# Will this change to a Trainium2 kernel pass its check?

The kernel runs 3 model parts in a row (fnetl, yuan, dsdec) on the 8 cores of one Trainium2 chip. It is written with Tile and Bass and kept as a source tree under src/, which a build step joins into one file. The check builds it, runs it in the instruction-level simulator with the race detector on, and compares the outputs with a reference. The source before the change passes.

## The change

~~~diff
--- a/src/dsdec/plan.py
+++ b/src/dsdec/plan.py
@@ -8,7 +8,7 @@
 def bufs():
     def b(name, shape, dtype, born, dies, landing=False, on=""):
         return Buf("d." + name, shape, dtype, STEP[born], STEP[dies], landing, on)
-    late = ("att", "sum"), ("o", "mlp"), ("o", "query")
+    late = ("mlp", "mlp"), ("mlp", "query"), ("mlp", "query")
     cache = []
     for i, (load, turn) in enumerate(late):
         cache += [
@@ -19,10 +19,10 @@
         ]
     return cache + [
         b("wq", (P, 16, HEADS * 192), BF16, "att", "query"),
-        b("wkv", (P, 16, KV), BF16, "sum", "query"),
-        b("uk", (P, CC, HEADS * P), BF16, "att", "sum"),
-        b("ukT", (P, HEADS, LAT), BF16, "sum", "query"),
-        b("uv", (P, CC, HEADS * P), BF16, "sum", "mix"),
+        b("wkv", (P, 16, KV), BF16, "att", "query"),
+        b("uk", (P, CC, HEADS * P), BF16, "att", "mlp"),
+        b("ukT", (P, HEADS, LAT), BF16, "mlp", "query"),
+        b("uv", (P, CC, HEADS * P), BF16, "mlp", "mix"),
         b("turner", (P, P), BF16, "norm1", "query"),
         b("wo", (P, HEADS, 2048), BF16, "mix", "mix"),
         b("wgu", (P, 16, 2, 2 * HALF), BF16, "attend", "end"),
@@ -77,11 +77,10 @@
         return lambda t, ins: pieces(t[:], tiles(ins["dsdec_" + name][:, :]))
     load("uk", heads("w_uk"), "att")
     load("wq", whole("w_q"), "att")
-    cache(0, "att")
-    cache(1, "o")
-    load("wkv", whole("w_kv"), "sum")
-    load("uv", heads("w_uv"), "sum")
-    cache(2, "o")
+    load("wkv", whole("w_kv"), "att")
+    for b in range(SEQS):
+        cache(b, "mlp")
+    load("uv", heads("w_uv"), "mlp")
     load("wgu", lambda t, ins: gate_up_parts(t, ins["dsdec_w_gate"], ins["dsdec_w_up"]), "attend")
     load("wo", whole("w_o"), "mix")
     for u in range(2):
--- a/src/schedule.py
+++ b/src/schedule.py
@@ -3,7 +3,7 @@
 from src.common import exchange, order, setup, vectors
 from src.common.kit import Kit
 from src.common.steps import STEP
-from src.common.types import ACT
+from src.common.types import ACT, BF16
 from src.dsdec import attend as dsdec_attend
 from src.dsdec import cache, finish, newtoken, query
 from src.dsdec import plan as dsdec_plan
@@ -72,7 +72,6 @@
     attend.last_scores(k, 0)
     scored = attend.bulk_scores(k, (4, 5))
     attend.last_mix(k, (1, 2))
-    k.stream.pump(STEP["att"])
     order.run(attend.bulk_softmax(k, scored))
     k.nc.scalar.preload_act_table(ACT.Silu)
     k.warm(1.5)
@@ -81,27 +80,28 @@
     order.run(bulk_o.project(k, FILL))
     norm2.added(k, "even", parts)
     norm2.normed(k, "even")
-    k.stream.pump(STEP["o"])
     k.warm(2)
     bulk_o.attended(k, (4, 5, 6))
-    k.stream.pump(STEP["sum"])
-    k.stream.pump(STEP["mlp"])
+    k.stream.gate(k.sb["y.x2T"][:1, 0, :16].bitcast(BF16))
+    k.stream.pump(STEP["att"])
     k.warm(2)
     thin_path.gate_up(k, (0, 1))
+    k.stream.gate(k.sb["y.s"][64:65, :32])
+    k.stream.pump(STEP["mlp"])
     k.warm(1)
     thin_path.down(k, (2, 3))
     order.run(cache.turn_up_keys(k, FILL))
-    order.run(cache.turn_cache(k, 0, FILL))
-    thin_path.finish(k, (0, 1))
     k.filler.add("norms", bulk_mlp.token_norms(k, (4, 5)))
     k.filler.add("gate_up", bulk_mlp.gate_up(k, FILL))
-    k.filler.fill(3)
+    k.filler.fill(6)
+    thin_path.finish(k, (0, 1))
+    k.filler.fill(6)
 def dsdec(k):
     query.run(k, (0, 1, 2, 3))
     for par in ("odd", "even"):
         norm2.store(k, par)
-    order.run(cache.turn_cache(k, 1, FILL))
-    order.run(cache.turn_cache(k, 2, FILL))
+    for b in range(3):
+        order.run(cache.turn_cache(k, b, FILL))
     norm2.output(k)
     k.filler.finish("gate_up")
     k.stream.pump(STEP["attend"])
~~~

## Review

The diff moves cache loads to step mlp, removes pumps for sum and o, and adds two calls of k.stream.gate with views of y.x2T and y.s. Where are gate, pump and the stream defined and called in src?

~~~text
$ grep -rnE '\.gate\(|def gate|\.pump\(|def pump|stream' src
src/schedule.py:24:        k.stream.pump(STEP["start"], window=99)
src/schedule.py:49:    k.stream.gate(k.sb["f.hT.odd"][:1, 0, :32])
src/schedule.py:50:    k.stream.pump(STEP["norm1"])
src/schedule.py:70:    k.stream.gate(k.sb["y.plain"][:1, 0, :32])
src/schedule.py:71:    k.stream.pump(STEP["qkv"])
src/schedule.py:75:    k.stream.pump(STEP["att"])
src/schedule.py:84:    k.stream.pump(STEP["o"])
src/schedule.py:87:    k.stream.pump(STEP["sum"])
src/schedule.py:88:    k.stream.pump(STEP["mlp"])
src/schedule.py:107:    k.stream.pump(STEP["attend"])
src/schedule.py:116:    k.stream.pump(STEP["mix"])
src/common/kit.py:3:from src.common.stream import Stream
src/common/kit.py:9:        self.stream = Stream(self, loads)
src/common/stream.py:27:def gate_up_parts(t, gate, up, kts=slice(0, 16)):
src/common/stream.py:39:        self.ring = [kit.tc.alloc_semaphore(f"stream{i}") for i in range(RING)]
src/common/stream.py:40:    def gate(self, result):
src/common/stream.py:42:    def pump(self, step, window=WINDOW):
src/common/stream.py:53:        with self.kit.tc.tile_critical(name=f"stream_{self.turn}", done=done):
src/common/thin_mlp.py:5:def gate_up(k, shared, w, half, bank):
src/fnetl/plan.py:3:from src.common.stream import Load, pieces, tiles
src/dsdec/plan.py:3:from src.common.stream import Load, down_parts, gate_up_parts, pieces, tiles
src/dsdec/finish.py:30:def gate_up(k, banks):
src/yuan/bulk_mlp.py:22:def gate_up(k, banks):
src/yuan/thin_path.py:4:def gate_up(k, banks):
src/yuan/plan.py:3:from src.common.stream import Load, down_parts, gate_up_parts, pieces, tiles
~~~

The grep showed that Stream is in src/common/stream.py, with gate at line 40 and pump at line 42, and that the calls are in src/schedule.py. How does gate order the loads behind a result?

~~~text
$ cat -n src/common/stream.py | sed -n '1,80p'
1	from dataclasses import dataclass
2	RING = 24
3	WINDOW = 12
4	DMA = 16
5	PIECE = 704
6	PART = 96 * 1024
7	def cut(dst, src, axis, most):
8	    n = dst.shape[axis]
9	    cuts = -(-n // most)
10	    out = []
11	    for c in range(cuts):
12	        part = (slice(None),) * axis + (slice(c * n // cuts, (c + 1) * n // cuts),)
13	        out.append((dst[part], src[part]))
14	    return out
15	def pieces(dst, src):
16	    out = []
17	    for d, s in cut(dst, src, 2, PIECE):
18	        row = d.shape[2] * 2
19	        out += cut(d, s, 1, max(1, PART // (8 * row)))
20	    return out
21	def tiles(ap):
22	    return ap.rearrange("(k p) n -> p k n", p=128)
23	def down_parts(t, w, half, u):
24	    full = w[u * half : u * half + 256, :].rearrange("(b p) n -> p b n", p=128)
25	    rest = w[u * half + 256 : (u + 1) * half, :].unsqueeze(1)
26	    return pieces(t[:, :2, :], full) + pieces(t[: half - 256, 2:3, :], rest)
27	def gate_up_parts(t, gate, up, kts=slice(0, 16)):
28	    rows = slice(kts.start * 128, kts.stop * 128)
29	    both = [(t[:, : kts.stop - kts.start, i, :], tiles(w[rows, :])) for i, w in enumerate((gate, up))]
30	    return [part for dst, src in both for part in pieces(dst, src)]
31	@dataclass
32	class Load:
33	    buf: str
34	    parts: object
35	    step: int
36	class Stream:
37	    def __init__(self, kit, loads):
38	        self.kit, self.loads, self.turn = kit, list(loads), 0
39	        self.ring = [kit.tc.alloc_semaphore(f"stream{i}") for i in range(RING)]
40	    def gate(self, result):
41	        self.kit.nc.sync.dma_start(out=self.kit.sb["gate"][:, : result.shape[1]], in_=result)
42	    def pump(self, step, window=WINDOW):
43	        kit, parts = self.kit, []
44	        while self.loads and self.loads[0].step <= step:
45	            load = self.loads.pop(0)
46	            tile = kit.sb[load.buf]
47	            parts += [(tile, dst, src) for dst, src in load.parts(tile, kit.ins)]
48	        while parts:
49	            now, parts = parts[:RING], parts[RING:]
50	            self.section(now, window)
51	    def section(self, parts, window):
52	        sync, done, sems = self.kit.nc.sync, {}, []
53	        with self.kit.tc.tile_critical(name=f"stream_{self.turn}", done=done):
54	            for tile, dst, src in parts:
55	                sems.append(self.ring[self.turn % RING])
56	                self.turn += 1
57	                if len(sems) > window:
58	                    sync.wait_ge(sems[-1 - window], DMA)
59	                sync.dma_start(out=dst, in_=src).then_inc(sems[-1], DMA)
60	                done[(sems[-1], DMA)] = [tile]
~~~

The same grep showed that src/schedule.py calls gate at lines 49 and 70. What is the emission order of the steps up to the moved pumps?

~~~text
$ cat -n src/schedule.py | sed -n '1,80p'
1	import itertools
2	from concourse import bass
3	from src.common import exchange, order, setup, vectors
4	from src.common.kit import Kit
5	from src.common.steps import STEP
6	from src.common.types import ACT
7	from src.dsdec import attend as dsdec_attend
8	from src.dsdec import cache, finish, newtoken, query
9	from src.dsdec import plan as dsdec_plan
10	from src.fnetl import dft, handover, mlp, norm1, norm2
11	from src.fnetl import plan as fnetl_plan
12	from src.yuan import attend, bulk_mlp, bulk_o, prepare, qkv, thin_path
13	from src.yuan import plan as yuan_plan
14	FILL = (4, 5, 6, 7)
15	def run(tc, ins, outs):
16	    bufs = setup.bufs() + vectors.bufs() + fnetl_plan.bufs() + yuan_plan.bufs() + dsdec_plan.bufs()
17	    loads = fnetl_plan.loads() + yuan_plan.loads() + dsdec_plan.loads()
18	    with tc.sbuf_pool(name="arena", bufs=1) as sbuf, tc.psum_pool(name="banks", bufs=1) as psum:
19	        k = Kit(tc, ins, outs, sbuf, psum, bufs, loads)
20	        k.bass, k.filler = bass, order.Filler()
21	        k.out_landings = norm2.landings(k.nc)
22	        landings = k.sb.landings() + [t[:, :, :] for t in k.out_landings.values()]
23	        dft.pads(k)
24	        k.stream.pump(STEP["start"], window=99)
25	        with exchange.opened(tc, landings) as k.ex, tc.manual_schedule():
26	            begin(k)
27	            fnet(k)
28	            yuan(k)
29	            dsdec(k)
30	def begin(k):
31	    setup.run(k)
32	    k.warm(3)
33	    dft.tables(k)
34	    dft.own_rows(k)
35	    vectors.load(k)
36	    vectors.load_own(k)
37	    dft.positions(k)
38	def fnet(k):
39	    norm1.run(k, dft.features(k))
40	    vectors.columns(k)
41	    norm1.fold(k, 2)
42	    vectors.run(k)
43	    norm1.residual(k)
44	    prepare.masks(k)
45	    prepare.swap(k)
46	    cache.pads(k)
47	    cache.rotation(k)
48	    order.run(mlp.up(k, "odd", (0, 1, 2, 3)))
49	    k.stream.gate(k.sb["f.hT.odd"][:1, 0, :32])
50	    k.stream.pump(STEP["norm1"])
51	    order.run(mlp.down(k, "odd", (0, 1, 2, 3)))
52	    order.run(mlp.up(k, "even", FILL))
53	    fold = prepare.fold(k)
54	    order.run(itertools.islice(fold, prepare.ON_DVE))
55	    norm2.added(k, "odd", norm2.sums(k, "odd", (0, 1)))
56	    norm2.normed(k, "odd")
57	    k.filler.add("down.even", mlp.down(k, "even", FILL, send=False))
58	    k.filler.fill(3.5)
59	    handover.send(k, (2, 3))
60	    order.run(fold)
61	    handover.send_residual(k, 0)
62	    k.filler.finish("down.even")
63	    prepare.tables(k, 1)
64	    k.warm(1.5)
65	def yuan(k):
66	    qkv.begin(k)
67	    for j in range(3):
68	        mlp.scatter(k, "even", j)
69	    qkv.run(k)
70	    k.stream.gate(k.sb["y.plain"][:1, 0, :32])
71	    k.stream.pump(STEP["qkv"])
72	    attend.last_scores(k, 0)
73	    scored = attend.bulk_scores(k, (4, 5))
74	    attend.last_mix(k, (1, 2))
75	    k.stream.pump(STEP["att"])
76	    order.run(attend.bulk_softmax(k, scored))
77	    k.nc.scalar.preload_act_table(ACT.Silu)
78	    k.warm(1.5)
79	    order.run(attend.bulk_mix(k, scored, (6, 7, 4, 5)))
80	    parts = norm2.sums(k, "even", (2, 3))
~~~

The reads showed the gate as a copy on the sync queue, and pumps in the printed order. The changed late list gives d.rot0 the last step mlp, yet the change turns cache 0 inside dsdec, behind query.run. Which files does src hold?

~~~text
$ wc -l src/*
    1 src/NAME
  206 src/build.py
   78 src/common/arena.py
   16 src/common/banks.py
   11 src/common/consts.py
   18 src/common/exchange.py
   20 src/common/kit.py
   27 src/common/norms.py
   26 src/common/order.py
   39 src/common/setup.py
    2 src/common/steps.py
   60 src/common/stream.py
   44 src/common/thin.py
   33 src/common/thin_mlp.py
   14 src/common/types.py
   82 src/common/vectors.py
   69 src/dsdec/attend.py
   39 src/dsdec/cache.py
   25 src/dsdec/config.py
   47 src/dsdec/finish.py
   28 src/dsdec/newtoken.py
   89 src/dsdec/plan.py
   30 src/dsdec/query.py
   19 src/fnetl/config.py
   46 src/fnetl/dft.py
   29 src/fnetl/handover.py
   45 src/fnetl/mlp.py
   44 src/fnetl/norm1.py
   31 src/fnetl/norm2.py
   64 src/fnetl/plan.py
    8 src/main.py
  127 src/schedule.py
   76 src/yuan/attend.py
   61 src/yuan/bulk_mlp.py
   31 src/yuan/bulk_o.py
   19 src/yuan/config.py
   91 src/yuan/plan.py
   35 src/yuan/prepare.py
   50 src/yuan/qkv.py
   17 src/yuan/thin_path.py
 1797 total
~~~

The schedule imports cache from src.dsdec, and the diff moves its turn_cache calls. Which tiles do turn_cache and turn_up_keys in src/dsdec/cache.py read and write, and on which engines?

~~~text
$ cat -n src/dsdec/cache.py | sed -n '1,80p'
1	from src.common.types import ALU, AXIS_X, P
2	from src.dsdec.config import CC, FIRST, HEADS, LAT, PAD, ROT, SEQS, SI
3	def turn_cache(k, b, banks):
4	    nc, lat, rot = k.nc, k.sb[f"d.lat{b}"], k.sb[f"d.rot{b}"]
5	    for c in range(CC):
6	        ps = k.ps.flip(banks)
7	        for i in range(SI):
8	            nc.tensor.transpose(ps[:, i * P : (i + 1) * P], lat[:, i, c * P : (c + 1) * P], k.ident[:])
9	        k.evac(k.sb[f"d.latT{b}"][:, c, :], ps[:, :])
10	        yield 0.6
11	    ps = k.ps.flip(banks)
12	    for i in range(SI):
13	        nc.tensor.transpose(ps[:ROT, i * P : (i + 1) * P], rot[:, i, :], k.ident[:])
14	    k.evac(k.sb[f"d.rotT{b}"][:, :], ps[:ROT, :])
15	    yield 0.6
16	def turn_up_keys(k, banks):
17	    for h in range(HEADS):
18	        ps = k.ps.flip(banks, cols=LAT)
19	        for c in range(CC):
20	            k.nc.tensor.transpose(ps[:, c * P : (c + 1) * P], k.sb["d.uk"][:, c, h * P : (h + 1) * P], k.ident[:])
21	        k.evac(k.sb["d.ukT"][:, h, :], ps[:, :])
22	        yield 0.3
23	def rotation(k):
24	    nc, turner = k.nc, k.sb["d.turner"]
25	    cos, sin = k.cols["dsdec_cos"], k.cols["dsdec_sin"]
26	    nc.vector.tensor_scalar_mul(turner[:], k.ident[:], cos)
27	    new = turner[:].rearrange("p (h two f) -> p h two f", h=HEADS, two=2)
28	    one = k.ident[:].rearrange("p (h two f) -> p h two f", h=HEADS, two=2)
29	    for to in range(2):
30	        nc.vector.scalar_tensor_tensor(new[:, :, to, :], one[:, :, 1 - to, :], sin, new[:, :, to, :], op0=ALU.mult, op1=ALU.add)
31	def pads(k):
32	    nc = k.nc
33	    nc.gpsimd.memset(k.sb["d.qT5"][:], 0.0)
34	    nc.gpsimd.memset(k.sb["d.mixT"][:, :, :FIRST], 0.0)
35	    own = k.sb["d.own"]
36	    rows = SEQS * PAD
37	    nc.vector.tensor_reduce(
38	        out=own[:], in_=k.ident[:rows, :rows].rearrange("p (b h) -> p b h", h=PAD), axis=AXIS_X, op=ALU.add
39	    )
~~~

turn_cache reads d.rot0. Hazard A is d.rot0 read after its last step; hazard D is the gate view. For hazard D the second gate reads y.s. Where in src/yuan/thin_path.py and which rows of it are written, before the gate at the end of gate_up?

~~~text
$ cat -n src/yuan/thin_path.py | sed -n '1,17p'
1	from src.common import thin, thin_mlp
2	from src.common.types import ALU
3	from src.yuan.config import BULK, EPS, HALF
4	def gate_up(k, banks):
5	    sb = k.sb
6	    rstd = thin.rstd(k, sb["y.ss"][:, BULK:], sb["y.small"], banks[1], EPS)
7	    shared = sb["y.xall"][:, :, :, BULK:]
8	    ps = thin_mlp.gate_up(k, shared, lambda kt: sb["y.wgu"][:, kt], HALF, banks[0])
9	    thin_mlp.hidden(k, ps, HALF, rstd, sb["y.s"], sb["y.hid"])
10	def down(k, banks):
11	    sb = k.sb
12	    thin_mlp.turn_hidden(k, sb["y.hid"], sb["y.hidT"], HALF, banks[0])
13	    thin.reduce(k, thin_mlp.down(k, sb["y.hidT"], lambda u: sb["y.wd"][:, u], HALF, banks[1]), sb["y.part"])
14	def finish(k, banks):
15	    y1 = k.sb["y.y1T"][:, :, BULK:]
16	    k.nc.vector.tensor_tensor(y1, thin.own_sum(k, banks[0]), k.sb["y.x2T"][:, :, BULK:], op=ALU.add)
17	    thin.share(k, y1, k.cols["dsdec_g_a own"], ("y.xg", "y.sqt", "y.row"), banks[1])
~~~

The thin path shares code with src/common/thin_mlp.py, and passes y.s to its hidden. Which rows of the s tile does it write, and on which engine?

~~~text
$ cat -n src/common/thin_mlp.py | sed -n '1,33p'
1	from src.common import thin
2	from src.common.types import ACT, ALU, GROUP, GROUPS, P
3	def blocks(half):
4	    return [(b, min(P, half - b)) for b in range(0, half, P)]
5	def gate_up(k, shared, w, half, bank):
6	    ps = k.ps.take(bank)
7	    thin.project(k, ps, shared, lambda kt: [w(kt)[:, g // 2, (g % 2) * half : (g % 2 + 1) * half] for g in range(GROUPS)])
8	    return ps
9	def hidden(k, ps, half, rstd, s, hid):
10	    low, high = slice(0, 64), slice(64, P)
11	    k.nc.scalar.activation(s[high, :half], ps[low, :half], ACT.Silu, scale=rstd[low])
12	    k.nc.vector.scalar_tensor_tensor(hid[high, :half], ps[high, :half], rstd[high], s[high, :half], op0=ALU.mult, op1=ALU.mult)
13	def turn_hidden(k, hid, hidT, half, bank):
14	    ps = k.ps.flip((bank,), cols=3 * 64)
15	    for b, (at, n) in enumerate(blocks(half)):
16	        k.nc.tensor.transpose(ps[:n, b * 64 : (b + 1) * 64], hid[64:P, at : at + n], k.ident[64:P, 64:P])
17	    full = 2 * 64
18	    k.nc.vector.tensor_copy(hidT[:, 0:2, :].rearrange("p b r -> p (b r)"), ps[:, :full])
19	    tail = blocks(half)[-1][1]
20	    k.nc.vector.tensor_copy(hidT[:tail, 2, :], ps[:tail, full:])
21	def down(k, hidT, w, half, bank):
22	    ps = k.ps.take(bank)
23	    parts = [(u, b, n) for u in range(2) for b, (_, n) in enumerate(blocks(half))]
24	    for u, b, n in parts:
25	        for g in range(GROUPS):
26	            k.nc.tensor.matmul(
27	                thin.group(ps, g)[:, :],
28	                hidT[:n, b, u * GROUP : (u + 1) * GROUP],
29	                thin.sums_columns(w(u)[:n, b, :], g),
30	                start=(u, b, n) == parts[0],
31	                stop=(u, b, n) == parts[-1],
32	            )
33	    return ps
~~~

hidden writes y.s from row 64 on by the scalar engine. Hazard A stays open: d.rot0 has last step mlp and is read behind query.run. What do the docs say of tiles placed at an explicit offset that overlap?

~~~text
$ grep -rnE 'offset=|overlap|manual_schedule|released|stale' docs
(library or docs, not printed)
~~~

Hazard E is the filler and its banks: fill(6) twice now stands where fill(3) stood, with turn_cache 0 moved behind it. How does src/common/order.py run the filler, and when does fill stop?

~~~text
$ cat -n src/common/order.py | sed -n '1,26p'
1	from collections import deque
2	class Filler:
3	    def __init__(self):
4	        self.jobs, self.done = deque(), set()
5	    def add(self, name, job):
6	        self.jobs.append((name, job))
7	    def fill(self, us):
8	        while us > 0 and self.jobs:
9	            name, job = self.jobs[0]
10	            try:
11	                us -= next(job)
12	            except StopIteration:
13	                self.done.add(name)
14	                self.jobs.popleft()
15	    def finish(self, name):
16	        while name not in self.done:
17	            self.fill(0.01)
18	def run(job):
19	    for _ in job:
20	        pass
21	def together(*jobs):
22	    jobs = list(jobs)
23	    while jobs:
24	        for job in list(jobs):
25	            if next(job, None) is None:
26	                jobs.remove(job)
~~~

Hazard E also needs the work that now runs ahead of thin_path.finish. Which inputs, banks and tiles do token_norms and gate_up in src/yuan/bulk_mlp.py use, and do they need what finish writes?

~~~text
$ cat -n src/yuan/bulk_mlp.py | sed -n '1,61p'
1	from src.common import norms
2	from src.common.thin_mlp import blocks
3	from src.common.types import ACT, ALU, CORES, P
4	from src.yuan.bulk_o import own_sum
5	from src.yuan.config import BULK, EPS, HALF, TILES
6	PARTS = [(u, b, at, n) for u in range(2) for b, (at, n) in enumerate(blocks(HALF))]
7	NORM_TILES = [(at, min(P, BULK - at)) for at in range(0, BULK, P)]
8	def token_norms(k, banks):
9	    nc, r2, ss, tok, diag = k.nc, k.sb["y.r2"], k.sb["y.ss"], k.sb["y.tok"], k.sb["y.diag"]
10	    ps = k.ps.take(banks[0], cols=8)
11	    for i, (at, n) in enumerate(NORM_TILES):
12	        nc.tensor.matmul(ps[:n, i : i + 1], ss[:, at : at + n], k.sb["mean_of"][:, :1], start=True, stop=True)
13	    for i, (at, n) in enumerate(NORM_TILES):
14	        norms.rsqrt(k, tok[:n, i : i + 1], ps[:n, i : i + 1], EPS)
15	        nc.vector.tensor_scalar_mul(diag[:n, i, :n], k.ident[:n, :n], tok[:n, i : i + 1])
16	    yield 0.2
17	    ps = k.ps.take(banks[1], cols=BULK)
18	    for i, (at, n) in enumerate(NORM_TILES):
19	        nc.tensor.matmul(ps[:, at : at + n], k.sb["ones"][:n, :], diag[:n, i, :n], start=True, stop=True)
20	    nc.vector.tensor_copy(r2[:], ps[:, :])
21	    yield 0.8
22	def gate_up(k, banks):
23	    nc, x, r2, gs, hb = (k.nc, *(k.sb["y." + s] for s in ("xall", "r2", "gs", "hb")))
24	    for i, (u, b, at, n) in enumerate(PARTS):
25	        w, both, col = k.sb["y.wgu"], [], u * HALF + at
26	        for which in range(2):
27	            ps = k.ps.next(banks, cols=BULK)
28	            for kt in range(16):
29	                nc.tensor.matmul(ps[:n, :], w[:, kt, which, col : col + n], x[:, kt // 2, kt % 2, :BULK], start=kt == 0, stop=kt == 15)
30	                if kt == 7:
31	                    yield 1.1
32	            scaled = gs[:n, i % 2, which, :]
33	            nc.vector.tensor_tensor(scaled, ps[:n, :], r2[:n, :], op=ALU.mult)
34	            both.append(scaled)
35	            yield 1.1
36	        nc.scalar.activation(both[0], both[0], ACT.Silu)
37	        nc.vector.tensor_tensor(hb[:n, i, :], both[0], both[1], op=ALU.mult)
38	def down(k, banks):
39	    nc, wd, hb, part = k.nc, k.sb["y.wd"], k.sb["y.hb"], k.sb["y.partd"]
40	    for m in range(2):
41	        for owner in range(CORES):
42	            ps, at = k.ps.next(banks, cols=BULK), (2 * owner + m) * P
43	            for i, (u, b, _, n) in enumerate(PARTS):
44	                nc.tensor.matmul(ps[:, :], wd[:n, u, b, at : at + P], hb[:n, i, :], start=i == 0, stop=i == len(PARTS) - 1)
45	            k.evac(part[:, m, owner, :], ps[:, :])
46	            yield 0.9
47	        k.ex.scatter(k.sb["y.recvd"][:, m], part[:, m], "R p S t -> S p R t")
48	def output(k, banks):
49	    nc, y1T, rows, out = k.nc, k.sb["y.y1T"], k.sb["y.rows"], k.sb["y.out"]
50	    flips = [k.ps.flip((bank,), cols=256) for bank in banks[1:]]
51	    for m in range(2):
52	        ps = own_sum(k, k.sb["y.recvd"][:, m], banks[0])
53	        nc.vector.tensor_tensor(y1T[:, m, :BULK], ps[:, :], k.sb["y.x2T"][:, m, :BULK], op=ALU.add)
54	        yield 1.0
55	        for ps, (at, n) in zip(flips, TILES):
56	            nc.tensor.transpose(ps[:n, m * P : (m + 1) * P], y1T[:, m, at : at + n], k.ident[:])
57	    for tile, (ps, (at, n)) in enumerate(zip(flips, TILES)):
58	        k.evac(rows[:n, tile, :], ps[:n, :])
59	        k.ex.gather(out[:n, tile], rows[:n, tile, :], "R q d -> S q R d")
60	        nc.sync.dma_start(out=k.outs[1][at : at + n, :].rearrange("q (r d) -> q r d", r=8), in_=out[:n, tile])
61	        yield 0.2
~~~

The filler stops between yields, and bulk_mlp.gate_up yields at kt == 7 inside an open accumulation. fill(6) takes 0.2 and 0.8 from token_norms and 5 yields of 1.1, the second takes 6 more: 11 yields, so the suspended point is mid-bank (hazard F). Which banks do next, take and flip in src/common/banks.py hand out?

~~~text
$ cat -n src/common/banks.py | sed -n '1,16p'
1	from src.common.types import BANK, BF16, F32, P
2	class Banks:
3	    def __init__(self, pool):
4	        self.pool, self.serial, self.turns = pool, 0, {}
5	    def take(self, bank, cols=512, dtype=F32, rows=P, banks=1):
6	        assert cols * (4 if dtype == F32 else 2) <= BANK * banks
7	        self.serial += 1
8	        name = f"ps{bank}_{self.serial}"
9	        return self.pool.tile([rows, cols], dtype, name=name, tag=name, offset=bank * BANK)
10	    def ring(self, *banks):
11	        turn = self.turns[banks] = self.turns.get(banks, -1) + 1
12	        return banks[turn % len(banks)]
13	    def next(self, banks, **kw):
14	        return self.take(self.ring(*banks), **kw)
15	    def flip(self, banks, cols=1024, rows=P):
16	        return self.take(self.ring(*banks), cols=cols, dtype=BF16, rows=rows)
~~~

banks.py keeps one ring for (4, 5, 6, 7). The grep of docs pointed to docs/trainium-docs/programming-models/02-tile.md, line 48, on hand-placed tiles. For hazard F the rule for a tile whose slot is taken by a later tile while it still has uses decides the outcome. What do the lines of the Tile page say of slots, last uses and waits that cannot end?

~~~text
$ grep -rnE '[Dd]eadlock|last use|slot.*(wait|release)|stale' docs/trainium-docs/programming-models/02-tile.md
(library or docs, not printed)
~~~

For hazard F line 206 of the Tile page says, of engines whose order manual_schedule fixes, that the compile stops when an instruction needs a slot that just a later instruction of the same engine frees. In the diff no filler call stands between the second fill(6) and finish("gate_up"), so the half-done accumulation stays open across the three turn_cache runs. Where d.rot0 is placed against tiles born at query stays open. Does the build stop on the cycle of hazard F?

## Verdict

1. The change replaces fill(3) with fill(6), finish, fill(6), and moves turn_cache(0) behind query.run.
2. bulk_mlp.py lines 28-31 yield at kt == 7, inside an open accumulation. Before: 3 - 0.2 - 0.8 = 2.0, so two yields of 1.1 ended at line 35, with the bank read.
3. Now: 6 - 1.0 = 5.0 takes 5 yields, 6 takes 6 more. Yield 11 of gate_up is odd, thus at kt == 7, in a bank of (4, 5, 6, 7).
4. The next filler call is finish("gate_up"). Before it, turn_cache takes CC + 1 flips for each of 3 caches (cache.py lines 5-11), on the same four-bank ring (banks.py lines 10-16), so the open bank is taken.
5. That transpose must wait for the last use of the old tile (Tile page, line 48). This use includes kt 8 to 15 on the tensor engine and the vector read, written later under manual_schedule (schedule.py line 25). Line 206 of the page: the compile stops with a deadlock. This risk weighs most, and fires.
6. Second gate: y.s is written from row 64 (thin_mlp.py line 11), where the gate's view begins; closed.
7. d.rot0 has last step mlp but is read behind query.run. Its placement was not computed: open. An overlap would likely also be a cycle.

Forecast: deadlock.

## The check

~~~text
tile_stack_fnetl_yuan_dsdec.py: 38 modules, 1629 lines
E   concourse.bass_interp.DeadlockException: Deadlock detected!
E   Tile ps5_120_1612 (needed by I-1613, InstMatmult from src/dsdec/cache.py:8) is waiting for a slot of tag 'ps5_120' (without tag= or offset=, a tile's tag is its name) of pool 'banks' (bufs=1); live tiles on the bytes of that tag's free slots: ps5_110_1473.
E   Tile d.wgu_1864 (needed by I-2477, InstRemoteWaitInc from src/common/stream.py:53) is waiting for a slot of tag 'd.wgu' (without tag= or offset=, a tile's tag is its name) of pool 'arena' (bufs=1); live tiles on the bytes of that tag's free slots: y.wgu_892.
E   If tiles on the same bytes must be live at the same time, give one of them other bytes, for example with offset= or a larger ring window.
Core 0 deadlocked waiting for tile slot ps5_120_1612 (space=PSUM, bytes=262144, tag=Some("ps5_120_banks_98")) in I-1613
Core 0 deadlocked waiting for tile slot d.wgu_1864 (space=SB, bytes=5603328, tag=Some("d.wgu_arena_95")) in I-2477
(cores stuck: [0]; every core's waits and its program are in check.log)
1 failed
~~~

## Finding the cause

The build stopped with ps5_110_1473 live under ps5_120, needed at cache.py:8, so the question of hazard F is answered yes. Which instructions does check.log name for ps5_110, for the waits at that point and for d.rot0?

~~~text
$ grep -rnE 'ps5_110|rot0|waiting for|live tiles' check.log
2:Core 0, ins I-1614, InstMatmult from src/dsdec/cache.py:8 deadlocked waiting for instruction I-1613, InstMatmult from src/dsdec/cache.py:8 to start in instruction I-1614
3:Core 0, ins I-1615, InstMatmult from src/dsdec/cache.py:8 deadlocked waiting for instruction I-1614, InstMatmult from src/dsdec/cache.py:8 to start in instruction I-1615
4:Core 0, ins I-1615, InstMatmult from src/dsdec/cache.py:8 deadlocked waiting for instruction I-1613, InstMatmult from src/dsdec/cache.py:8 to start in instruction I-1615
5:Core 0, ins I-1616, InstMatmult from src/dsdec/cache.py:8 deadlocked waiting for instruction I-1613, InstMatmult from src/dsdec/cache.py:8 to start in instruction I-1616
6:Core 0, ins I-1616, InstMatmult from src/dsdec/cache.py:8 deadlocked waiting for instruction I-1615, InstMatmult from src/dsdec/cache.py:8 to start in instruction I-1616
7:Core 0, ins I-1616, InstMatmult from src/dsdec/cache.py:8 deadlocked waiting for instruction I-1614, InstMatmult from src/dsdec/cache.py:8 to start in instruction I-1616
8:Core 0, ins I-1617, InstMatmult from src/dsdec/cache.py:8 deadlocked waiting for instruction I-1614, InstMatmult from src/dsdec/cache.py:8 to start in instruction I-1617
9:Core 0, ins I-1617, InstMatmult from src/dsdec/cache.py:8 deadlocked waiting for instruction I-1616, InstMatmult from src/dsdec/cache.py:8 to start in instruction I-1617
10:Core 0, ins I-1617, InstMatmult from src/dsdec/cache.py:8 deadlocked waiting for instruction I-1613, InstMatmult from src/dsdec/cache.py:8 to start in instruction I-1617
11:Core 0, ins I-1617, InstMatmult from src/dsdec/cache.py:8 deadlocked waiting for instruction I-1615, InstMatmult from src/dsdec/cache.py:8 to start in instruction I-1617
12:Core 0, ins I-1618, InstMatmult from src/dsdec/cache.py:8 deadlocked waiting for instruction I-1614, InstMatmult from src/dsdec/cache.py:8 to start in instruction I-1618
13:Core 0, ins I-1618, InstMatmult from src/dsdec/cache.py:8 deadlocked waiting for instruction I-1616, InstMatmult from src/dsdec/cache.py:8 to start in instruction I-1618
14:Core 0, ins I-1618, InstMatmult from src/dsdec/cache.py:8 deadlocked waiting for instruction I-1613, InstMatmult from src/dsdec/cache.py:8 to start in instruction I-1618
15:Core 0, ins I-1618, InstMatmult from src/dsdec/cache.py:8 deadlocked waiting for instruction I-1617, InstMatmult from src/dsdec/cache.py:8 to start in instruction I-1618
16:Core 0, ins I-1618, InstMatmult from src/dsdec/cache.py:8 deadlocked waiting for instruction I-1615, InstMatmult from src/dsdec/cache.py:8 to start in instruction I-1618
17:Core 0, ins I-1619, InstMatmult from src/dsdec/cache.py:8 deadlocked waiting for instruction I-1614, InstMatmult from src/dsdec/cache.py:8 to start in instruction I-1619
18:Core 0, ins I-1619, InstMatmult from src/dsdec/cache.py:8 deadlocked waiting for instruction I-1616, InstMatmult from src/dsdec/cache.py:8 to start in instruction I-1619
[cut]
~~~

The fix concerns the yields between the filler's stops. Which lines of src/schedule.py hold the changed fill calls now, so that an edit can meet one of them alone?

~~~text
$ grep -rnE 'filler|turn_cache|thin_path.finish|def dsdec' src/schedule.py
20:        k.bass, k.filler = bass, order.Filler()
57:    k.filler.add("down.even", mlp.down(k, "even", FILL, send=False))
58:    k.filler.fill(3.5)
62:    k.filler.finish("down.even")
94:    k.filler.add("norms", bulk_mlp.token_norms(k, (4, 5)))
95:    k.filler.add("gate_up", bulk_mlp.gate_up(k, FILL))
96:    k.filler.fill(6)
97:    thin_path.finish(k, (0, 1))
98:    k.filler.fill(6)
99:def dsdec(k):
104:        order.run(cache.turn_cache(k, b, FILL))
106:    k.filler.finish("gate_up")
111:    k.filler.add("down", bulk_mlp.down(k, FILL))
112:    k.filler.fill(1.5)
117:    k.filler.fill(3.5)
120:    k.filler.fill(5)
122:    k.filler.finish("down")
~~~

The count of yields rests on HALF and the block list. What are their values in src/yuan/config.py, so that PARTS and NORM_TILES are known?

~~~text
$ grep -rnE 'BULK|HALF|TILES|T,|T =' src/yuan/config.py
2:T, D, HEADS, E = 320, 2048, 2, 128
5:BULK = 288
6:HALF = 344
8:SLOT = 400
9:TILES = [(0, 128), (128, 128), (256, 64)]
15:    "yuan_w_o": (SPLIT, None),
18:    "yuan_w_down": (SPLIT, None),
~~~

The log showed eight matmuls of cache.py:8 from I-1613 on, then cache.py:13, so the stop is at the fourth flip of a cache; the waits name d.wgu and no d.rot0 or tile of query.run. schedule.py holds fill(6) at lines 96 and 98, and HALF is 344. Does an even number of gate_up yields let the build end?

The message names ps5_120, first written at cache.py:8, while ps5_110 is still live on bank 5. The change set fill(6) at lines 96 and 98 of schedule.py. The first takes 0.2 + 0.8 from token_norms and 5 yields of 1.1 from bulk_mlp.gate_up; the second takes 6 yields. Each accumulation yields at kt == 7 (line 31) and after its read (line 35), so 11 yields leave the sixth one half done, likely ps5_110. The four-bank ring then gives bank 5 to the fourth flip of turn_cache. That transpose waits for matmuls kt 8 to 15, which finish("gate_up") writes later on the tensor engine under manual_schedule. The d.wgu wait likely follows from it, since y.wgu is still in use.

~~~diff
--- a/src/schedule.py
+++ b/src/schedule.py
@@ -95,7 +95,7 @@
     k.filler.add("gate_up", bulk_mlp.gate_up(k, FILL))
     k.filler.fill(6)
     thin_path.finish(k, (0, 1))
-    k.filler.fill(6)
+    k.filler.fill(7)
 def dsdec(k):
     query.run(k, (0, 1, 2, 3))
     for par in ("odd", "even"):
~~~

The second fill takes 7 yields, as 6 times 1.1 is 6.6 and below 7. The total is 12, so the sixth accumulation is read before the caches are turned. The build ends without the cycle, and the check likely passes; the span of d.rot0 in the plan remains the one doubt.

~~~text
tile_stack_fnetl_yuan_dsdec.py: 38 modules, 1629 lines
Relative error of output 0 in the simulator: 2.918e-03
Relative error of output 1 in the simulator: 5.866e-03
Relative error of output 2 in the simulator: 6.558e-03
1 passed
~~~

## Why

In src/schedule.py the two calls fill(6) stop bulk_mlp.gate_up after 5 + 6 = 11 yields. Yield 11 comes at kt == 7, so the sixth accumulation is half done when turn_cache takes banks from the same ring (4, 5, 6, 7); its matmuls kt 8 to 15 are written later, by finish("gate_up"), under manual_schedule. The build stopped: ps5_120, needed at src/dsdec/cache.py:8, waited for the bytes of ps5_110. With fill(7) as the second fill, 12 yields, the check passed; no printed line names the instruction that kept ps5_110 live.

In these runs an accumulation left open on the ring's banks across turn_cache (11 yields) failed, while stops after the accumulation's read (2 yields before the change, 12 in the passing version) held, as did the stop at 5 yields across thin_path.finish, which uses banks 0 and 1.

Read before the verdict: src/common/stream.py:1-80, src/schedule.py:1-80, src/dsdec/cache.py:1-80, src/yuan/thin_path.py:1-17, src/common/thin_mlp.py:1-33, src/common/order.py:1-26, src/yuan/bulk_mlp.py:1-61, src/common/banks.py:1-16.
